# Will this change to a Trainium2 kernel pass its check?

The kernel runs 3 model parts in a row (internlm, longf, tinymoe) on the 8 cores of one Trainium2 chip. It is written with Tile and Bass and kept as a source tree under src/, which a build step joins into one file. The check builds it, runs it in the instruction-level simulator with the race detector on, and compares the outputs with a reference. The source before the change passes.

## The change

~~~diff
--- a/src/common/order.py
+++ b/src/common/order.py
@@ -6,4 +6,7 @@
         engine.nop().then_inc(self.sems[n], 1)
     def hold(self, queue, n):
         queue.wait_ge(self.sems[n], 1)
+    def hold_sends(self, n):
+        with self.tc.tile_critical(name=f"hold_{n}", done={}):
+            self.hold(self.tc.nc.gpsimd, n)
 
--- a/src/common/softmax.py
+++ b/src/common/softmax.py
@@ -1,16 +1,15 @@
 from src.common.types import ALU, FN, FREE
 def exponents(nc, weights, scores, scale, small):
-    low, bias, total = (small[:, n, :] for n in range(3))
     for n, score in enumerate(scores):
-        nc.vector.reduce_max(low[:, n : n + 1], score, axis=FREE, negate=True)
-    nc.vector.tensor_single_scalar(bias, low, scale, ALU.mult)
-    for n, score in enumerate(scores):
-        one = slice(n, n + 1)
-        nc.scalar.activation(weights[n], score, FN.Exp, bias=bias[:, one], scale=scale, accum_out=total[:, one])
+        low, bias, total = (small[:, m, n : n + 1] for m in range(3))
+        nc.vector.reduce_max(low, score, axis=FREE, negate=True)
+        nc.vector.tensor_single_scalar(bias, low, scale, ALU.mult)
+        nc.scalar.activation(weights[n], score, FN.Exp, bias=bias, scale=scale, accum_out=total)
 def normalize(nc, weights, small):
-    nc.vector.reciprocal(small[:, 3, :], small[:, 2, :])
     for n, tile in enumerate(weights):
-        nc.vector.tensor_scalar_mul(tile, tile, small[:, 3, n : n + 1])
+        total, inverse = (small[:, m, n : n + 1] for m in (2, 3))
+        nc.vector.reciprocal(inverse, total)
+        nc.vector.tensor_scalar_mul(tile, tile, inverse)
 def softmax(nc, weights, scores, scale, small):
     exponents(nc, weights, scores, scale, small)
     normalize(nc, weights, small)
--- a/src/schedule.py
+++ b/src/schedule.py
@@ -102,7 +102,9 @@
             lambda: own.finish(k, self.link, p),
         )
         return {
+            "mark": lambda n: k.marks.pass_by(k.nc.tensor, n),
             "mark_sent": lambda n: k.marks.pass_by(k.nc.gpsimd, n),
+            "hold_sends": lambda n: k.marks.hold_sends(n),
             "late_consts": lambda: k.consts.late(),
             "warm": lambda n: keep_warm(k.nc, k.flips.take("warm", [P, 512], F32)[:], p.w_o[:, 0, 0:512], 2 * n),
             "near_consts": lambda: near.constants(k, p),
--- a/src/score.py
+++ b/src/score.py
@@ -38,7 +38,9 @@
 own_lift = step("own_lift")
 own_lower = step("own_lower")
 spread_norm = step("spread_norm")
+mark = step("mark")
 mark_sent = step("mark_sent")
+hold_sends = step("hold_sends")
 warm = step("warm")
 load_heads = step("load_heads")
 load_biases = step("load_biases")
@@ -66,23 +68,23 @@
     flip_weights(3), turn(4), mix(3), flip_heads(4), begin_weights(4), near_out(1), near_out(2), end_weights(4), near_out(3),
 )
 CROSSING = (
-    mark_sent(1), load_lift(0, 1, after=1), load_lower(0, after=1), links(0), near_consts(),
-    flip2(0), project2(0), flip2(1), flip_heads2(0), project2(1), flip2(2),
-    store_near(1, 2, 3), flip_heads2(1), project2(2), flip_weights(4), flip_heads2(2),
+    links(0), near_consts(), flip2(0), project2(0), flip2(1), flip_heads2(0), project2(1), flip2(2), mark(1),
+    load_lift(0, 1, after=1), store_near(1, 2, 3), flip_heads2(1), project2(2), flip_weights(4), flip_heads2(2),
 )
 LONGF = (
-    near_attend(0), mix(4), near_attend(1), near(0), near_attend(2), near_attend(3), mark_sent(2), load_lift(1, after=2),
-    flip_rows(), weigh2(0), far_out(1), far_out(2), near_out(4),
+    near_attend(0), mix(4), near_attend(1), near(0), warm(2), near_attend(2), near_attend(3),
+    flip_rows(), weigh2(0), mark(2), load_lift(1, after=2), load_lower(0, after=2), far_out(1), far_out(2), near_out(4),
     near(1), far_out(3), near(2), near_out(0), near(3), near(4), near(5), near(6),
     flip2(3), project2(3), load_small(),
     near(7), mark_sent(3), load_lower(1, after=3), load_lift(2), flip_heads2(3), far_out(4), far_out(0), load_own(),
     near(8), store_near(4), links(1),
 )
 TINYMOE = (
-    flip3(), flip_weights2(0), weigh2(1), mix2(0), lift(0, 0), scales(), flip_weights2(1), weigh2(2), lift(0, 1), mix2(1),
-    factors(), flip_weights2(2), weigh2(3), lift(0, 2), mix2(2), lift(0, 3), flip_weights2(3), mix2(3), own(0), gate(0),
-    load_lower(2), load_lift(3), lift(1), gate(1), load_lift(4), spread_norm(0), spread_norm(1), send_far(),
-    lower(0), load_lower(3), own(1), lift(2), own(2), gate(2), lower(1), load_lower(4), store_far(), expert(3), expert(4),
+    flip3(), flip_weights2(0), weigh2(1), mix2(0), lift(0, 0), lift(0, 1), scales(), flip_weights2(1), weigh2(2), lift(0, 2),
+    mix2(1), lift(0, 3), load_lift(3), factors(), gate(0), flip_weights2(2), lift(1, 0), weigh2(3), mix2(2), lift(1, 1),
+    flip_weights2(3), mix2(3), own(0), load_lower(2), lift(1, 2), lift(1, 3), load_lift(4), gate(1),
+    spread_norm(0), spread_norm(1), lower(0), load_lower(3), own(1), lift(2), own(2), gate(2), lower(1), load_lower(4),
+    expert(3), expert(4), mark(4), hold_sends(4), send_far(), store_far(),
     own_lift(0), own_lift(1), own_lift(2), own_lower(0), own_lower(1), own_lower(2), own_lower(3), own_lower(4),
     own_lower(5), own(3), lower(4), finish(0), own(4), finish(1), finish(2),
 )
~~~

## Review

The change adds hold_sends and a tensor-side mark, and moves mark, load, lift and send steps in src/score.py. The question is what objects the steps of src/schedule.py are bound to and what the load and send steps of internlm call.

~~~text
$ cat -n src/schedule.py | sed -n '1,80p'
1	from contextlib import ExitStack
2	from src import score
3	from src.common.exchange import exchange
4	from src.common.pe import keep_warm
5	from src.common.program import Program
6	from src.common.types import F32, P
7	from src.internlm import attention as attention1
8	from src.internlm import loads as loads1
9	from src.internlm import output as output1
10	from src.internlm import qkv as qkv1
11	from src.internlm import tokens as tokens1
12	from src.internlm.config import STEPS as STEPS1
13	from src.internlm.config import TILES as TILES1
14	from src.internlm.plan import Plan as Plan1
15	from src.longf import attention as attention2
16	from src.longf import loads as loads2
17	from src.longf import near, own
18	from src.longf import params as params2
19	from src.longf import qkv as qkv2
20	from src.longf import tokens as tokens2
21	from src.longf.plan import Plan as Plan2
22	from src.tinymoe import experts as experts3
23	from src.tinymoe import loads as loads3
24	from src.tinymoe import output as output3
25	from src.tinymoe import tokens as tokens3
26	from src.tinymoe.pipeline import Pipeline
27	from src.tinymoe.plan import Plan as Plan3
28	QUARTER = STEPS1 // 4
29	LATER_SENDS = 12
30	class Schedule:
31	    def __init__(self, k):
32	        self.k, self.core, self.pool_core = k, k.nc.sync.partition_id(), k.nc.gpsimd.partition_id()
33	        self.one, self.two, self.three = Plan1(k), Plan2(k), Plan3(k)
34	        self.links = ExitStack()
35	        self.link = self.mark = None
36	        self.steps = self.internlm() | self.longf() | self.tinymoe()
37	    def connect(self, outs, sends, stream=None, spare=0):
38	        self.links.close()
39	        self.link = self.links.enter_context(exchange(self.k.tc, outs, sends, stream, spare))
40	    def play(self, steps):
41	        for step in steps:
42	            self.mark = step.after
43	            self.steps[step.name](*step.numbers)
44	    def load(self, loads):
45	        self.k.stream.load(loads, self.mark)
46	    def begin(self):
47	        self.load(loads1.first_loads(self.k, self.one))
48	        self.connect([t[:] for t in self.one.mix_all[:-1] + [self.one.y_near[i] for i in (1, 2, 3)]], 2 * TILES1 - 3, spare=LATER_SENDS)
49	    def internlm(self):
50	        k, p = self.k, self.one
51	        return {
52	            "load_w_o": lambda: self.load(loads1.output_loads(k, p, self.pool_core)),
53	            "stats": lambda i: tokens1.statistics(k, p, i, self.pool_core),
54	            "flip": lambda i: tokens1.flip_tokens(k, p, i),
55	            "fold": lambda c: tokens1.fold_gain(k, p, c),
56	            "project": lambda i, q: qkv1.project(k, p, i, range(q * QUARTER, (q + 1) * QUARTER)),
57	            "turn": lambda i: qkv1.turn_heads(k, p, i),
58	            "flip_heads": lambda i: qkv1.flip_heads(k, p, i),
59	            "weigh": lambda i: attention1.weigh(k, p, i),
60	            "begin_weights": lambda i: attention1.begin_weights(k, p, i),
61	            "end_weights": lambda i: attention1.end_weights(k, p, i),
62	            "flip_weights": lambda i: attention1.flip_weights(k, p, i),
63	            "mix": lambda i: attention1.mix_values(k, self.link, p, i),
64	            "near_out": lambda i: output1.project_near(k, self.link, p, i),
65	            "far_out": lambda i: output1.project_far(k, p, i),
66	            "send_far": lambda: output1.send_far(self.link, p),
67	            "store_near": lambda *tiles: output1.store_near(k, p, tiles),
68	            "store_far": lambda: output1.store_far(k, self.link, p),
69	        }
70	    def longf(self):
71	        k, p = self.k, self.two
72	        def near_links():
73	            arrivals = (p.near_mix_all, p.near_parts, p.near_sum, self.one.mix_all[-1], self.one.y_near[4])
74	            self.connect([t[:] for t in arrivals], 5, "near")
75	        def last_links():
76	            arrivals = (p.mix_all, p.midT_all, p.parts, self.three.parts, self.three.y_all, self.one.y_far)
77	            self.connect([t[:] for t in arrivals], 7, "last")
78	        group = attention2.near_group()
79	        tile = attention2.tile_group
80	        near_steps = (
~~~

src/score.py fixes the step order and Step.after sets self.mark at src/schedule.py line 42. The question is the rest of the steps table and what the collectives close and open.

~~~text
$ cat -n src/schedule.py | sed -n '80,159p'
80	        near_steps = (
81	            lambda: near.begin_projection(k, p, self.one),
82	            lambda: near.end_projection(k, p),
83	            lambda: near.norm_mid(k, p),
84	            lambda: near.flip_mid(k, p),
85	            lambda: near.lift(k, p),
86	            lambda: near.begin_lower(k, p),
87	            lambda: near.lower(k, self.link, p),
88	            lambda: near.sum_parts(k, self.link, p),
89	            lambda: near.finish(k, p),
90	        )
91	        near_attention = (
92	            lambda: attention2.score_heads(k, p, group),
93	            lambda: attention2.soften(k, p, group),
94	            lambda: attention2.flip_weights(k, p, group),
95	            lambda: (attention2.mix_values(k, p, group, p.near_mix[:]), attention2.gather_near(self.link, p)),
96	        )
97	        own_steps = (
98	            lambda: attention2.scatter_own(self.link, p),
99	            lambda: own.project(k, p),
100	            lambda: own.gather_mid(k, self.link, p),
101	            lambda: own.scatter_parts(self.link, p),
102	            lambda: own.finish(k, self.link, p),
103	        )
104	        return {
105	            "mark_sent": lambda n: k.marks.pass_by(k.nc.gpsimd, n),
106	            "late_consts": lambda: k.consts.late(),
107	            "warm": lambda n: keep_warm(k.nc, k.flips.take("warm", [P, 512], F32)[:], p.w_o[:, 0, 0:512], 2 * n),
108	            "near_consts": lambda: near.constants(k, p),
109	            "flip_rows": lambda: params2.flip_rows(k, p),
110	            "spread_norm": lambda n: own.spread_norm(k, p, n),
111	            "flip2": lambda j: tokens2.flip_tokens(k, p, self.one, j),
112	            "project2": lambda j: qkv2.project(k, p, j),
113	            "flip_heads2": lambda j: qkv2.flip_heads(k, p, j),
114	            "links": lambda n: (near_links, last_links)[n](),
115	            "load_heads": lambda: self.load(loads2.head_loads(k, p, self.pool_core)),
116	            "load_biases": lambda: self.load(loads2.bias_loads(k, p, self.core)),
117	            "load_rows": lambda: self.load(loads2.row_loads(k, p)),
118	            "load_own": lambda: loads2.load_own_rows(k, p, self.one),
119	            "weigh2": lambda j: attention2.weigh(k, p, tile(j)),
120	            "flip_weights2": lambda j: attention2.flip_weights(k, p, tile(j)),
121	            "mix2": lambda j: attention2.mix_values(k, p, tile(j), p.mix[:, j * 128 : (j + 1) * 128]),
122	            "near_attend": lambda n: near_attention[n](),
123	            "near": lambda n: near_steps[n](),
124	            "own": lambda n: own_steps[n](),
125	            "own_lift": lambda f: own.lift(k, p, f),
126	            "own_lower": lambda s: own.lower(k, p, s),
127	        }
128	    def tinymoe(self):
129	        k, p = self.k, self.three
130	        sums, hidden = {}, {}
131	        def lift(x, *quarters):
132	            for quarter in quarters or range(4):
133	                experts3.lift(k, p, x, quarter, sums.setdefault(x, []))
134	        def gate(x):
135	            hidden[x] = experts3.gate(k, p, x, sums[x])
136	        pipeline = Pipeline(k.tc)
137	        def step(x):
138	            hidden[x] = pipeline.step(k, p, x, hidden[x - 1], self.sums)
139	        def lower(x):
140	            if x == 0:
141	                self.sums = experts3.output_banks(k)
142	            experts3.lower(k, p, x, hidden[x], self.sums)
143	        last_steps = (
144	            lambda: (output3.partial(k, p, self.sums), output3.scatter(self.link, p)),
145	            lambda: output3.finish(k, self.link, p),
146	            lambda: self.link.collect([self.two.landed, p.landed], lambda: (own.store_output(k, self.two), output3.store(k, p))),
147	        )
148	        return {
149	            "load_small": lambda: self.load(loads3.small_loads(k, p)),
150	            "load_lift": lambda x, *which: self.load(loads3.lift_loads(k, p, x, which or (0, 1))),
151	            "load_lower": lambda x: self.load(loads3.lower_loads(k, p, x)),
152	            "flip3": lambda: tokens3.flip_tokens(k, p, self.two),
153	            "scales": lambda: tokens3.scales(k, p),
154	            "factors": lambda: tokens3.factors(k, p),
155	            "lift": lift,
156	            "gate": gate,
157	            "lower": lower,
158	            "expert": step,
159	            "finish": lambda n: last_steps[n](),
~~~

TINYMOE before the change sent far rows before lower(0). Open hazards so far: expert weight buffers refilled earlier, PSUM rings refilled earlier, sends reordered inside the last collective, gpsimd blocking at mark 4, and the per-column softmax. The question is how the PSUM rings are set up.

~~~text
$ cat -n src/common/program.py | sed -n '1,60p'
1	from src.common.arena import END, SMALL, Area, Arena, Banks
2	from src.common.consts import Consts
3	from src.common.order import Marks
4	from src.common.stream import Stream
5	CONSTANTS_END = SMALL + 1088
6	class Program:
7	    def __init__(self, tc, ins, outs, stack):
8	        self.tc, self.nc, self.ins, self.outs = tc, tc.nc, ins, outs
9	        self.arena = Arena(tc, stack)
10	        self.consts = Consts(self.nc, Area(self.arena, SMALL, CONSTANTS_END))
11	        self.marks = Marks(tc)
12	        self.stream = Stream(tc, self.marks)
13	        self.flips = Banks(self.arena, [0, 1])
14	        self.pairs = Banks(self.arena, [2, 3])
15	        self.wide = Banks(self.arena, [2, 3, 4, 5], width=2)
16	        self.turns = Banks(self.arena, [5, 4])
17	        self.mixes = Banks(self.arena, [5])
18	        self.heads = Banks(self.arena, [6, 7])
19	        self.outputs = Banks(self.arena, [7, 6])
20	        self.near = Banks(self.arena, [2, 3], width=2)
21	        self.scores = Banks(self.arena, [4, 5, 0, 1, 4, 5, 4, 5, 4, 5])
22	        self.sums = Banks(self.arena, [6, 7])
23	        self.lifts = Banks(self.arena, [2, 3, 2, 3, 4, 5, 2, 3, 4, 5])
24	        self.lone = Banks(self.arena, [0])
25	        self.own = Banks(self.arena, [4, 5, 0])
26	    def area(self, start=CONSTANTS_END, end=END):
27	        return Area(self.arena, start, end)
~~~

The change moves lift(1, 0) and load_lift(3) ahead. The question is which tiles the expert weights and the gated, lifted and hidden rings of src/tinymoe/plan.py use, and how deep they are.

~~~text
$ cat -n src/tinymoe/plan.py | sed -n '1,60p'
1	from src.common.arena import A, B, C, D
2	from src.common.memory import GATHERED, WORK, WORK_END
3	from src.common.types import BF16, CORES, F32, P
4	from src.tinymoe.config import COLUMNS, EXPERTS, HIDDEN, HIDDEN_STEPS, SOURCE_WIDTH, STEPS, TOKENS, WIDTH
5	MATRIX = 12_288
6	PLACES = (
7	    (A, "attn1-moe", A + 2 * MATRIX, "attn1-moe"),
8	    (B, "load-moe", B + 2 * MATRIX, "crit2-moe"),
9	    (C + MATRIX, "ffn2-moe", C, "moe"),
10	    (A, "moe2", A + 2 * MATRIX, "moe2"),
11	    (B, "moe2", B + 2 * MATRIX, "moe2"),
12	)
13	class Plan:
14	    def __init__(self, k):
15	        a = k.arena
16	        self.gate, self.up, self.down = [], [], []
17	        for lift, lift_life, lower, lower_life in PLACES:
18	            self.gate.append(a.sbuf("gate", [P, STEPS, HIDDEN], BF16, lift, lift_life))
19	            self.up.append(a.sbuf("up", [P, STEPS, HIDDEN], BF16, lift + MATRIX, lift_life))
20	            self.down.append(a.sbuf("down", [P, HIDDEN_STEPS, WIDTH], BF16, lower, lower_life))
21	        s = k.area(WORK + 2048, WORK_END - 1760)
22	        self.gated = s.ring("gated", [P, HIDDEN_STEPS, TOKENS], F32, 2, "moe-moe2")
23	        self.lifted = s.ring("lifted", [P, HIDDEN_STEPS, TOKENS], F32, 2, "moe-moe2")
24	        self.hT = s.take("hT", [P, STEPS, TOKENS], BF16, "moe-moe2")
25	        self.root = s.take("root3", [P, TOKENS], F32, "moe-moe2")
26	        self.factor = s.take("factor", [P, EXPERTS, TOKENS], F32, "moe-moe2")
27	        source = SOURCE_WIDTH // P
28	        d = k.area(D + 3520, GATHERED)
29	        self.scale = d.take("scale3", [TOKENS, 1], F32, "moe")
30	        self.high = d.take("high", [TOKENS, 1], BF16, "moe")
31	        self.low = d.take("low", [TOKENS, 1], F32, "moe")
32	        self.scales = d.take("scales", [TOKENS, 2, TOKENS], BF16, "moe")
33	        self.yT = d.take("yT", [P, source, TOKENS], BF16, "moe")
34	        self.squares = d.take("squares", [P, source, TOKENS], BF16, "moe")
35	        self.hidden = k.area(D, D + 1536).ring("hidden3", [P, HIDDEN_STEPS, TOKENS], BF16, 2, "moe-moe2")
36	        self.gain = s.take("gain3", [P, STEPS // 2, 2], BF16, "attn2-moe2")
37	        self.gates = s.take("gates", [TOKENS, EXPERTS], BF16, "attn2-moe2")
38	        s = k.area(GATHERED, GATHERED + 10_240)
39	        self.parts = s.take("parts3", [TOKENS, CORES, COLUMNS], BF16, "ffn2-out")
40	        self.y_all = s.take("y3_all", [TOKENS, CORES, COLUMNS], BF16, "ffn2-out")
41	        self.total = s.take("total3", [TOKENS, COLUMNS], BF16, "ffn2-out")
42	        self.part = a.sbuf("part3", [TOKENS, WIDTH], BF16, C, "moe2-out")
~~~

src/tinymoe/plan.py lines 6-12 place expert 3's gate and up at A over expert 0's, expert 4's at B over expert 1's. The change moves send_far and store_far together. The question is what send_far, store_near and store_far in src/internlm/output.py issue and on which queues.

~~~text
$ cat -n src/internlm/output.py | sed -n '1,50p'
1	from src.common.evac import copy
2	from src.common.first import on_first
3	from src.common.pe import chain
4	from src.common.types import CORES, F32, P
5	from src.internlm.config import FAR_COLUMNS, NEAR_COLUMNS, QUERIES, READ, TILES
6	def project_columns(k, plan, i, w, x):
7	    out = k.outputs.take("proj", [P, x.shape[-1]], F32)
8	    heads = [(plan.mix_all[i][:, r, g, :], w[:, r, g, :]) for r in range(CORES) for g in range(QUERIES)]
9	    chain(k.nc, out[:], [(k.consts.ident[:], x), *heads])
10	    return out
11	def packed(plan, i, near=False):
12	    at = plan.y_far.shape[-1] - NEAR_COLUMNS if near else i * FAR_COLUMNS
13	    return plan.y_far[:, :, at : at + (NEAR_COLUMNS if near else FAR_COLUMNS)]
14	def project_near(k, link, plan, i):
15	    out = project_columns(k, plan, i, plan.w_near, plan.x_near[:, i, :])
16	    if i == 0:
17	        copy(k.nc, "act", packed(plan, 0, near=True)[:, 0, :], out[:])
18	        return
19	    y = plan.y.take()
20	    copy(k.nc, "dve", y[:], out[:])
21	    link.gather(plan.y_near[i][:], y[:], "R t c -> S t R c")
22	def project_far(k, plan, i):
23	    out = project_columns(k, plan, i, plan.w_far, plan.x_far[:, i, :])
24	    copy(k.nc, "act", packed(plan, i)[:, 0, :], out[:])
25	def send_far(link, plan):
26	    plan.landed = link.to_first([plan.y_far[:, 1:, :]], [(lambda rank: plan.y_far[:, rank, :], plan.y_far[:, 0, :])])
27	def store_near(k, plan, tiles):
28	    def store():
29	        for i in tiles:
30	            rows = k.outs[0][i * P : (i + 1) * P, 0:READ]
31	            k.nc.sync.dma_start(out=rows, in_=plan.y_near[i][:].rearrange("t r c -> t (r c)"))
32	    on_first(k.tc, store)
33	def store_far(k, link, plan):
34	    def store():
35	        for i in range(TILES):
36	            rows = k.outs[0][i * P : (i + 1) * P, READ:].rearrange("t (r c) -> t r c", r=CORES)
37	            k.nc.sync.dma_start(out=rows, in_=packed(plan, i))
38	        rows = k.outs[0][0:P, 0:READ].rearrange("t (r c) -> t r c", r=CORES)
39	        k.nc.sync.dma_start(out=rows, in_=packed(plan, 0, near=True))
40	    link.collect([plan.landed], store)
~~~

output.py lines 26-40 pair send_far with collect on landed, and line 26 routes the far send through first.py. The question is which engines and waits src/common/first.py emits for the send to the first core and for collect.

~~~text
$ cat -n src/common/first.py | sed -n '1,45p'
1	from concourse.replica_groups import PhysicalAddress, get_dma_mask_from_physical, logical_to_physical_core_id
2	from src.common.types import CORES, ENGINE
3	NODE = 128
4	def arms(tc, *engines):
5	    for arm in tc.SwitchCoreId(list(engines), n=NODE):
6	        yield arm.logical % CORES, arm
7	def route(arm):
8	    phys = int(logical_to_physical_core_id(arm.logical - arm.logical % CORES, arm.node_id_4))
9	    return PhysicalAddress.from_phys(phys, node_id=arm.node_id_4), get_dma_mask_from_physical(arm.pa.phys, phys)
10	def send(tc, handle, sem, pairs):
11	    gains = 0
12	    for rank, arm in arms(tc, ENGINE.Pool):
13	        if rank == 0:
14	            handle.wait_entry_barrier(synchronizes=[landing(0) for landing, _ in pairs])
15	            continue
16	        first, mask = route(arm)
17	        for landing, src in pairs:
18	            handle.remote_dma(landing(rank), src, remote_sem=sem, pid=first.pnc, routing_id=first.rid, dma_engine_mask=mask)
19	        gains += mask.bit_count() * len(pairs) if arm.logical < CORES else 0
20	    return gains
21	def on_first(tc, store):
22	    for rank, _ in arms(tc, ENGINE.SP):
23	        if rank == 0:
24	            store()
25	def collect(tc, handle, received, store):
26	    for rank, _ in arms(tc, ENGINE.Pool, ENGINE.SP, ENGINE.Activation):
27	        if rank == 0:
28	            for sem, gain, landings in received:
29	                handle.wait_inc(sem, gain, acquire=landings)
30	            store()
~~~

hold_sends opens tile_critical with an empty done and a gpsimd wait. The question is where docs/ describes done and the order in which the scheduler lays down instructions.

~~~text
$ grep -rnE 'tile_critical|done=|nop\(|program order|reorder|in_order|priority' docs
(library or docs, not printed)
~~~

The docs grep pointed to docs/trainium-docs/programming-models/02-tile.md lines 110-160 on instruction order and done. The question is whether traced order holds and how done values count.

~~~text
$ cat -n docs/trainium-docs/programming-models/02-tile.md | sed -n '108,168p'
(library or docs, not printed)
~~~

The same pages say that the default scheduler may leave traced order. The question is whether src/ sets a scheduler or order option, and where WORK and GATHERED are set.

~~~text
$ grep -rnE 'TileContext|schedul|order|play\(|Y_ALL|GATHERED|WORK\b|WORK_END|MIX_ALL|\bC\b|\bD\b' src
src/tinymoe/plan.py:1:from src.common.arena import A, B, C, D
src/tinymoe/plan.py:2:from src.common.memory import GATHERED, WORK, WORK_END
src/tinymoe/plan.py:9:    (C + MATRIX, "ffn2-moe", C, "moe"),
src/tinymoe/plan.py:21:        s = k.area(WORK + 2048, WORK_END - 1760)
src/tinymoe/plan.py:28:        d = k.area(D + 3520, GATHERED)
src/tinymoe/plan.py:35:        self.hidden = k.area(D, D + 1536).ring("hidden3", [P, HIDDEN_STEPS, TOKENS], BF16, 2, "moe-moe2")
src/tinymoe/plan.py:38:        s = k.area(GATHERED, GATHERED + 10_240)
src/tinymoe/plan.py:42:        self.part = a.sbuf("part3", [TOKENS, WIDTH], BF16, C, "moe2-out")
src/main.py:2:from src.schedule import run
src/schedule.py:40:    def play(self, steps):
src/schedule.py:162:    with tc.manual_schedule():
src/schedule.py:166:            s.play(steps)
src/internlm/plan.py:1:from src.common.arena import A, B, C, D, Ring
src/internlm/plan.py:2:from src.common.memory import GATHERED, WORK, WORK_END, X_OWN, Y_ALL
src/internlm/plan.py:9:        self.x = [a.sbuf("x", [P, WIDTH], BF16, C + 4096 * i, "load-attn1") for i in tiles]
src/internlm/plan.py:10:        size, at, self.w = STEPS // CHUNKS, C + 20_480, []
src/internlm/plan.py:16:        self.xT = Ring(a, "xT", [P, STEPS, P], BF16, D, 2, "attn1")
src/internlm/plan.py:17:        self.mix_all = [a.sbuf("mix_all", [P, CORES, QUERIES, P], BF16, GATHERED + 4096 * i, "load-proj1") for i in tiles]
src/internlm/plan.py:18:        s = k.area(D + 28_672, D + 36_864)
src/internlm/plan.py:22:        s = k.area(X_OWN, Y_ALL)
src/internlm/plan.py:26:            i: a.sbuf("y_near", [P, CORES, NEAR_COLUMNS], BF16, Y_ALL + 1536 * (i - 1), "load-attn2") for i in tiles if i
src/internlm/plan.py:28:        self.y_far = a.sbuf("y_far", [P, CORES, PACK], BF16, Y_ALL + 6144, "load-attn2")
src/internlm/plan.py:31:        s = k.area(WORK, WORK_END)
src/common/arena.py:4:A, B, C, D = (n * SLOT for n in range(4))
src/common/memory.py:1:from src.common.arena import C, D, END
src/common/memory.py:5:Y_ALL = X_OWN + 2560
src/common/memory.py:6:BIASES = Y_ALL + 5 * 4096
src/common/memory.py:7:WORK = BIASES + 1792
src/common/memory.py:8:WORK_END = END
src/common/memory.py:9:EARLY = C
src/common/memory.py:10:LATE = C + 12_288
src/common/memory.py:11:GATHERED = D + 8192
src/common/program.py:3:from src.common.order import Marks
src/longf/plan.py:1:from src.common.arena import D
src/longf/plan.py:2:from src.common.memory import BIASES, EARLY, GATHERED, LATE, WEIGHTS2, WORK, WORK_END, X_OWN, Y_ALL
src/longf/plan.py:13:        s = k.area(BIASES, WORK)
src/longf/plan.py:26:        s = k.area(WORK, WORK_END - 1760)
src/longf/plan.py:44:        s = k.area(D + 1536, D + 3520)
src/longf/plan.py:47:        s = k.area(WORK_END - 1760, WORK_END)
src/longf/plan.py:50:        s = k.area(X_OWN, Y_ALL)
(47 lines in all)
~~~

src/schedule.py line 162 plays all steps under manual_schedule, and the doc says done values count from entry. gate(0) now comes before weigh2(3), mix2(2) and mix2(3) and writes tiles at WORK + 2048 and D. The question is which attention tiles src/longf/plan.py places in WORK and D.

~~~text
$ cat -n src/longf/plan.py | sed -n '1,70p'
1	from src.common.arena import D
2	from src.common.memory import BIASES, EARLY, GATHERED, LATE, WEIGHTS2, WORK, WORK_END, X_OWN, Y_ALL
3	from src.common.types import BF16, CORES, F32, P
4	from src.longf.config import HALF, HEADS, HIDDEN_STEPS, NEAR, NEAR_TILES, OWN, OWN_COLUMNS, QKV, ROWS, STEPS, TILES, TOKENS, WIDTH
5	class Plan:
6	    def __init__(self, k):
7	        a = k.arena
8	        s = k.area(WEIGHTS2, X_OWN)
9	        self.w_qkv = s.take("w2_qkv", [P, STEPS, QKV], BF16, "load-attn2")
10	        self.w_o = s.take("w2_o", [P, STEPS, WIDTH], BF16, "load-ffn2")
11	        self.w_up = s.take("w2_up", [P, STEPS, HIDDEN_STEPS * P], BF16, "load-ffn2")
12	        self.w_down = s.take("w2_down", [P, HIDDEN_STEPS, WIDTH], BF16, "load-ffn2")
13	        s = k.area(BIASES, WORK)
14	        self.rows = s.take("rows", [ROWS, WIDTH], BF16, "load-ffn2")
15	        self.b_up = s.take("b_up", [HIDDEN_STEPS, P], BF16, "load-ffn2")
16	        self._attention(k)
17	        self._near(k)
18	        self._own(k)
19	    def _attention(self, k):
20	        s = k.area(EARLY, LATE)
21	        self.weights = s.ring("weights2", [P, 3, P], BF16, 4, "attn2-crit2")
22	        self.weightsT = s.ring("weights2T", [P, 3, P], BF16, 4, "attn2-crit2")
23	        self.small = s.ring("small2", [P, 4, HEADS], F32, 4, "attn2-crit2")
24	        self.qkv = s.take("qkv2", [P, TILES, QKV], BF16, "attn2-crit2")
25	        self.qkT = s.take("qk2T", [P, 2, TOKENS], BF16, "attn2-crit2")
26	        s = k.area(WORK, WORK_END - 1760)
27	        self.mix = s.take("mix2", [P, TOKENS], BF16, "attn2-ffn2")
28	        self.mix_all = s.take("mix2_all", [P, CORES, OWN], BF16, "attn2-ffn2")
29	        self.near_wide = s.take("near_wide", [NEAR, WIDTH], BF16, "crit2")
30	        self.scored, self.weighted, self.flipped = {}, {}, {}
31	    def _near(self, k):
32	        s = k.area(LATE, LATE + 24_576)
33	        self.xT = s.ring("x2T", [P, STEPS, P], BF16, 2, "attn2-crit2")
34	        self.near_mix = s.take("near_mix", [P, NEAR], BF16, "attn2-crit2")
35	        self.near_mix_all = s.take("near_mix_all", [P, CORES, NEAR], BF16, "attn2-crit2")
36	        self.near_mask = s.take("near_mask", [NEAR, NEAR_TILES * P], BF16, "attn2-crit2")
37	        self.picks = [s.take("pick", [P, NEAR], BF16, "attn2-crit2") for _ in range(2)]
38	        self.near_hidden = s.take("near_hidden", [P, HIDDEN_STEPS, NEAR], BF16, "crit2")
39	        self.near_midT = s.take("near_midT", [P, STEPS, NEAR], BF16, "crit2")
40	        self.near_part = s.take("near_part", [NEAR, WIDTH], BF16, "crit2")
41	        self.near_parts = s.take("near_parts", [NEAR, CORES, OWN_COLUMNS], BF16, "attn2-crit2")
42	        self.near_sum = s.take("near_sum", [NEAR, CORES, OWN_COLUMNS + 6], F32, "attn2-crit2")
43	        self.near_total = s.take("near_total", [NEAR, OWN_COLUMNS + 6], F32, "crit2")
44	        s = k.area(D + 1536, D + 3520)
45	        self.norms = s.take("norms", [P, 2, HALF], BF16, "attn2-ffn2")
46	        self.params = s.take("params", [P, 2 * STEPS + 1, 8], F32, "attn2-ffn2")
47	        s = k.area(WORK_END - 1760, WORK_END)
48	        self.scratch = s.ring("scratch2", [P, 24], F32, 2, "crit2-ffn2")
49	    def _own(self, k):
50	        s = k.area(X_OWN, Y_ALL)
51	        self.total = s.take("total2", [P, STEPS, OWN], BF16, "ffn2")
52	        self.midT = s.take("mid2T", [P, STEPS, OWN], BF16, "ffn2")
53	        s = k.area(WEIGHTS2, WEIGHTS2 + 4608)
54	        self.hidden = s.take("hidden2", [P, HIDDEN_STEPS, TOKENS], BF16, "ffn2-out")
55	        self.wide = s.take("wide2", [P, HALF], BF16, "ffn2-out")
56	        self.y = s.take("y2", [P, HALF], BF16, "ffn2-out")
57	        s = k.area(WEIGHTS2 + 4608, WEIGHTS2 + 13_824)
58	        self.part = s.take("part2", [P, CORES, STEPS, OWN], BF16, "moe")
59	        s = k.area(GATHERED + 12_288, GATHERED + 20_480)
60	        self.midT_all = s.take("mid2T_all", [P, CORES, STEPS, OWN], BF16, "attn2-ffn2")
61	        self.x_own = s.take("x2_own", [P, HALF], BF16, "attn2-ffn2")
62	        self.eighth = s.take("b_down_eighth", [P, STEPS], F32, "attn2-ffn2")
63	        s = k.area(D + 28_672, D + 36_864)
64	        self.parts = s.take("parts2", [P, CORES, STEPS * OWN], BF16, "attn2-ffn2")
~~~

longf/plan.py lines 20-29 put mix and mix_all ahead of WORK + 2048 and the attention ring at EARLY = C, so gate(0) at D and WORK + 2048 and load_lift(3) at A stay off them, while load_lower(2) still follows mix2(3). gate and lift of the experts are steps that moved ahead of attention. The question is which tiles src/tinymoe/experts.py writes in gate and lift, and which bank it takes for the output sums.

~~~text
$ cat -n src/tinymoe/experts.py | sed -n '1,50p'
1	from src.common.pe import chain
2	from src.common.types import ALU, F32, FN, P
3	from src.tinymoe.config import BANK_COLUMNS, EXPERTS, HIDDEN_STEPS, SOURCE_WIDTH, STEPS, TOKENS, WIDTH
4	def lift_banks(k, count=2):
5	    return [k.lifts.take("lift", [P, HIDDEN_STEPS, TOKENS], F32) for _ in range(count)]
6	def lift_matrix(k, plan, w, bank, steps):
7	    for f in steps:
8	        last = chain(k.nc, bank[:, f, :], [(w[:, s, f * P : (f + 1) * P], plan.hT[:, s, :]) for s in range(STEPS)])
9	    return last
10	def lift(k, plan, x, quarter, sums):
11	    which, half = divmod(quarter, 2)
12	    if half == 0:
13	        sums += lift_banks(k, 1)
14	    lift_matrix(k, plan, (plan.gate, plan.up)[which][x], sums[which], (2 * half, 2 * half + 1))
15	def gate(k, plan, x, sums):
16	    nc = k.nc
17	    gated, lifted, hidden = plan.gated.take(), plan.lifted.take(), plan.hidden.take()
18	    wide = [P, HIDDEN_STEPS, TOKENS]
19	    nc.vector.tensor_tensor(gated[:], sums[0][:], plan.root[:].unsqueeze(1).to_broadcast(wide), ALU.mult)
20	    nc.scalar.activation(gated[:], gated[:], FN.Silu)
21	    nc.vector.tensor_tensor(lifted[:], sums[1][:], plan.factor[:, x, :].unsqueeze(1).to_broadcast(wide), ALU.mult)
22	    nc.vector.tensor_tensor(hidden[:], gated[:], lifted[:], ALU.mult)
23	    return hidden
24	def lower(k, plan, x, hidden, sums):
25	    for c, bank in enumerate(sums):
26	        for f in range(HIDDEN_STEPS):
27	            columns = plan.down[x][:, f, c * BANK_COLUMNS : (c + 1) * BANK_COLUMNS]
28	            first, last = (x, f) == (0, 0), (x, f) == (EXPERTS - 1, HIDDEN_STEPS - 1)
29	            end = k.nc.tensor.matmul(bank[:], lhsT=hidden[:, f, :], rhs=columns, start=first, stop=last, skip_group_check=True)
30	        if x == 0:
31	            residual(k, plan, c, bank)
32	    return end
33	def residual(k, plan, c, bank):
34	    for at in range(0, BANK_COLUMNS, 2 * P):
35	        s = (c * BANK_COLUMNS + at) // (2 * P) % (SOURCE_WIDTH // (2 * P))
36	        for b in range(2):
37	            out = bank[:, at + b : at + 2 * P : 2]
38	            k.nc.tensor.matmul(out, lhsT=plan.yT[:, 2 * s + b, :], rhs=k.consts.eighth[:], start=False, stop=False, skip_group_check=True)
39	def output_banks(k):
40	    return [k.arena.psum("down3", [TOKENS, BANK_COLUMNS], F32, bank) for bank in (1, 6, 7)][: WIDTH // BANK_COLUMNS]
~~~

The question is whether 02-tile.md lines 168-215 place traced order on each engine under manual_schedule.

~~~text
$ cat -n docs/trainium-docs/programming-models/02-tile.md | sed -n '168,220p'
(library or docs, not printed)
~~~

02-tile.md lines 168-215 confirmed traced order per engine under manual_schedule. The question for this run is whether the changed order passes.

## Verdict

1. The change moves loads, the far send and gate(0), paces with PE marks, adds warm(2) and makes softmax work per column.
2. SBUF: gate(0) now precedes mix2(3). hidden3 lies at D..D+1536, below norms (longf/plan.py 44); gated starts at WORK+2048, likely just past mix and mix_all (26-28; TOKENS and OWN of longf were not printed). load_lift(3) overwrites A (tinymoe/plan.py 7, 10) after lift(0, 3); load_lift(4) follows lift(1, 3); load_lower(2) at C still follows mix2(3). y_far at Y_ALL+6144 is likely not reused; the grep was cut.
3. PSUM: lift(1, 0) retakes bank 2 after gate(0) read it (program.py 23). warm(2) shifts flips by one; down3 on bank 1 starts at lower(0), after flip_weights2(3).
4. Semaphores: each mark gives one increment (order.py 6). Done values count from a section's entry (02-tile.md 147, 157).
5. Order: manual_schedule (schedule.py 162) keeps each engine's traced order. The gpsimd wait on mark 4 stands behind the sends of own(0) and own(2); PE reaches mark(4) without the far send. store_far's collect waits on rank 0 for peers whose marks do not need it.
6. Heaviest risk: the gpsimd wait inside the last collective with done={}. Its collective rules were not read, so it stays open, but no cycle was found. Softmax values are unchanged. Likely passes.

Forecast: passes.

## The check

~~~text
tile_stack_internlm_longf_tinymoe.py: 39 modules, 1423 lines
Relative error of output 0 in the simulator: 3.731e-03
Relative error of output 1 in the simulator: 7.041e-03
Relative error of output 2 in the simulator: 8.213e-03
1 passed
~~~

## What the pass rests on

The changed kernel passes, with relative errors of 3.731e-03, 7.041e-03 and 8.213e-03. Only traced order keeps hold_sends behind the sends that PE needs. The question is how src/schedule.py lines 158-172 open the region that keeps that order.

~~~text
$ cat -n src/schedule.py | sed -n '158,176p'
158	            "gate": gate,
159	            "lower": lower,
160	            "expert": step,
161	            "finish": lambda n: last_steps[n](),
162	        }
163	def run(tc, ins, outs, stack):
164	    with tc.manual_schedule():
165	        s = Schedule(Program(tc, ins, outs, stack))
166	        s.begin()
167	        for steps in (score.INTERNLM, score.CROSSING, score.LONGF, score.TINYMOE):
168	            s.play(steps)
169	        s.links.close()
~~~

A smaller region needs the engine names and the rule for engines left out. The question is where lib/concourse declares manual_schedule.

~~~text
$ grep -rnE 'def manual_schedule|EngineType\.DVE|EngineType\.Vector|manual_schedule\(engines' lib/concourse/tile_rust.pyi
(library or docs, not printed)
~~~

The question is which line of src/common/types.py names ENGINE and which lines of src/ use its members, so that a patch can name engines with certainty.

~~~text
$ grep -rnE 'ENGINE|EngineType' src
src/common/first.py:2:from src.common.types import CORES, ENGINE
src/common/first.py:12:    for rank, arm in arms(tc, ENGINE.Pool):
src/common/first.py:22:    for rank, _ in arms(tc, ENGINE.SP):
src/common/first.py:26:    for rank, _ in arms(tc, ENGINE.Pool, ENGINE.SP, ENGINE.Activation):
src/common/types.py:7:ENGINE = mybir.EngineType
src/longf/loads.py:4:from src.common.types import ENGINE, P
src/longf/loads.py:29:    for rank, _ in arms(k.tc, ENGINE.SP):
~~~

src/schedule.py line 164 opens manual_schedule with no engines, so the order of every engine in the region is the written one, and tile_rust.pyi line 667 declares it. The question is what its stub says of engines left out.

~~~text
$ cat -n lib/concourse/tile_rust.pyi | sed -n '645,694p'
(library or docs, not printed)
~~~

The patch has to name four engines, of which PE, Activation and SP appeared in docs or src. The question is the name of the vector engine in lib/concourse/tile.py.

~~~text
$ grep -rnE 'EngineType\.(DVE|Vector|Dve)\b' lib/concourse/tile.py
(nothing)
~~~

No line of lib/concourse/tile.py matched a DVE or Vector engine name, and lines 645-694 gave no rule for engines left out; 02-tile.md lines 194-203 say that those keep the scheduler's choice. The question is whether leaving only Pool's name out of line 164 lets hold_sends run ahead and hang.

hold_sends is a section with done={} that names no tile, and its gpsimd wait on mark_4 has no dependency on the tensor nop that meets it. The written order of Pool in manual_schedule (src/schedule.py line 164) keeps it behind the sends of own(0) and own(2). Without that order the section is ready at once and likely moves ahead of the send of own(0). PE should then wait in own(1) for mix_all and never reach mark(4), and Pool never reach the send: likely a deadlock of the run on mark_4.

~~~diff
--- a/src/schedule.py
+++ b/src/schedule.py
@@ -3,7 +3,7 @@
 from src.common.exchange import exchange
 from src.common.pe import keep_warm
 from src.common.program import Program
-from src.common.types import F32, P
+from src.common.types import ENGINE, F32, P
 from src.internlm import attention as attention1
 from src.internlm import loads as loads1
 from src.internlm import output as output1
@@ -161,7 +161,7 @@
             "finish": lambda n: last_steps[n](),
         }
 def run(tc, ins, outs, stack):
-    with tc.manual_schedule():
+    with tc.manual_schedule(engines={ENGINE.PE, ENGINE.Activation, ENGINE.DVE, ENGINE.SP}):
         s = Schedule(Program(tc, ins, outs, stack))
         s.begin()
         for steps in (score.INTERNLM, score.CROSSING, score.LONGF, score.TINYMOE):
~~~

Deadlock in the simulator: the Pool engines likely wait for mark_4 while PE waits for an arrival, such as mix_all, whose send stands behind that wait on Pool.

~~~text
tile_stack_internlm_longf_tinymoe.py: 39 modules, 1423 lines
Relative error of output 0 in the simulator: 3.731e-03
Relative error of output 1 in the simulator: 7.041e-03
Relative error of output 2 in the simulator: 8.213e-03
1 passed
~~~

The run showed no hang with Pool left out of the written order, so the forecast was wrong and that order alone does not carry the change. The next candidate is gate(0) standing ahead of lift(1, 0), since src/common/program.py line 23 gives both experts banks 2 and 3. The question is whether the kernel fails when gate(0) is written just behind gate(1).

The lifts ring (src/common/program.py line 23) gives experts 0 and 1 the same banks 2 and 3, and gate(0) on the vector engine reads expert 0's sums (src/tinymoe/experts.py lines 19 and 21) before lift(1, 0) takes bank 2. With gate(0) behind gate(1), gate(1) waits for the sums of lift(1), lift(1) waits for banks that gate(0) frees, and gate(0) stands behind gate(1) in the written vector order: likely a cycle that Tile refuses at the build.

~~~diff
--- a/src/score.py
+++ b/src/score.py
@@ -81,8 +81,8 @@
 )
 TINYMOE = (
     flip3(), flip_weights2(0), weigh2(1), mix2(0), lift(0, 0), lift(0, 1), scales(), flip_weights2(1), weigh2(2), lift(0, 2),
-    mix2(1), lift(0, 3), load_lift(3), factors(), gate(0), flip_weights2(2), lift(1, 0), weigh2(3), mix2(2), lift(1, 1),
-    flip_weights2(3), mix2(3), own(0), load_lower(2), lift(1, 2), lift(1, 3), load_lift(4), gate(1),
+    mix2(1), lift(0, 3), load_lift(3), factors(), flip_weights2(2), lift(1, 0), weigh2(3), mix2(2), lift(1, 1),
+    flip_weights2(3), mix2(3), own(0), load_lower(2), lift(1, 2), lift(1, 3), load_lift(4), gate(1), gate(0),
     spread_norm(0), spread_norm(1), lower(0), load_lower(3), own(1), lift(2), own(2), gate(2), lower(1), load_lower(4),
     expert(3), expert(4), mark(4), hold_sends(4), send_far(), store_far(),
     own_lift(0), own_lift(1), own_lift(2), own_lower(0), own_lower(1), own_lower(2), own_lower(3), own_lower(4),
~~~

Deadlock at the build: Tile's scheduler likely reports instructions or tile slots waiting on each other, with lift(1, 0) waiting for bank 2 and gate(0) held behind gate(1) on the vector engine.

~~~text
tile_stack_internlm_longf_tinymoe.py: 39 modules, 1423 lines
E   concourse.bass_interp.DeadlockException: Deadlock detected!
E   Tile lift_286_2167 (needed by I-2168, InstMatmult from src/common/pe.py:6) is waiting for a slot of tag 'lift_286' (without tag= or offset=, a tile's tag is its name) of pool 'banks' (bufs=1); live tiles on the bytes of that tag's free slots: lift_267_1974.
E   If tiles on the same bytes must be live at the same time, give one of them other bytes, for example with offset= or a larger ring window.
Core 0 deadlocked waiting for tile slot lift_286_2167 (space=PSUM, bytes=262144, tag=Some("lift_286_banks_100")) in I-2168
(cores stuck: [0]; every core's waits and its program are in check.log)
1 failed
~~~

## Why

The changed src/score.py writes gate(0) ahead of lift(1, 0). The lifts ring (src/common/program.py line 23) gives experts 0 and 1 banks 2 and 3, where gate(0) reads expert 0's sums (src/tinymoe/experts.py lines 19 and 21). With gate(0) behind gate(1), gate(1) needed lift(1)'s sums and lift(1) the banks that gate(0) reads; the build stopped, lift_286 waiting for a slot on bytes where lift_267 was live. No run isolates the other moves, the marks, warm(2) or the softmax.

The first try slipped in holding that only the written Pool order keeps hold_sends behind the sends; with Pool left out of manual_schedule the kernel passed too.

To carry away: with gate(0) written before expert 1's lift the kernel passed, and with it behind gate(1) the build found a deadlock over a bank.

Read before the verdict: src/schedule.py:1-80, src/schedule.py:80-159, src/common/program.py:1-60, src/tinymoe/plan.py:1-60, src/internlm/output.py:1-50, src/common/first.py:1-45, docs/trainium-docs/programming-models/02-tile.md:108-168, src/longf/plan.py:1-70, src/tinymoe/experts.py:1-50, docs/trainium-docs/programming-models/02-tile.md:168-220.
